# Will this change to a Trainium2 kernel pass its check?

The kernel runs 3 model parts in a row (persimmon, moonl, qwen317) on the 8 cores of one Trainium2 chip. It is written with Tile and Bass and kept as a source tree under src/, which a build step joins into one file. The check builds it, runs it in the instruction-level simulator with the race detector on, and compares the outputs with a reference. The source before the change passes.

## The change

~~~diff
--- a/src/persimmon/norm_in.py
+++ b/src/persimmon/norm_in.py
@@ -41,11 +41,12 @@
         for _ in range(n):
             last = job.pe.matmul(bank.f32, x[:, :128], x[:, :512], start=True, stop=True)
         self.warmed = job.P.tick(last)
-    def stats(self, t):
-        job, room, x = self.job, self.rooms.next(), getattr(self.job.mem, f"input{t}")
+    def stats(self, t, parts=range(4)):
+        job, x = self.job, getattr(self.job.mem, f"input{t}")
+        room = self.rooms.next() if parts.start == 0 else self.tile[t][1]
         job.touch(room.t, x)
         hold(job.dve, job.x_marks[t], room.free)
-        self.tile[t] = x, room, part_stats(job, [(i, x[:, 512 * i : 512 * i + 512]) for i in range(4)], room.t[:])
+        self.tile[t] = x, room, part_stats(job, [(i, x[:, 512 * i : 512 * i + 512]) for i in parts], room.t[:])
     def root(self, t):
         x, room, last = self.tile[t]
         self.job.touch(room.t)
--- a/src/persimmon/opening.py
+++ b/src/persimmon/opening.py
@@ -16,11 +16,12 @@
         plan.load_norm_columns(job, columns)
         tables.load_identity(job)
         plan.load_projections(job, 0)
-        tables.load(job)
+        plan.load_rows(job, self.rows)
         plan.load_tile(job, 1)
         plan.load_projections(job, 1)
+        tables.load(job)
         plan.load_tile(job, 2)
-        plan.load_rows(job, self.rows, self.angles)
+        plan.load_angles(job, self.angles)
         plan.load_own_rows(job, 0, batches[0])
         self.own = [[b.landed()] for b in batches]
         norms.constants(job)
@@ -36,21 +37,16 @@
         norm_in.columns(job, columns.landed())
         self.entry.norm(0)
         self.enter(0)
-        tables.cast_rest(job)
+        spread_rows(job, self.rows.landed(), self.angles.landed(), self.banks(2))
         measured = norm_in.measure_own(job, self.own[1])
-        self.entry.stats(1)
+        self.entry.stats(1, range(0, 2))
         normed = norm_in.norm_own(job, measured)
-        self.entry.root(1)
-        self.entry.norm(1)
-        self.entry.warm(m.banks[5], 7)
+        self.entry.stats(1, range(2, 4))
+        self.entry.warm(m.banks[5], 5)
         self.part(0, range(0, 8))
         job.touch(m.firstT1)
         marks, _ = norm_in.flip(job, m.normed1, norm_in.ROWS, m.firstT1, normed, m.banks[4:6])
         job.result([m.firstT1], marks)
-    def spread(self, vectors):
-        tables.vectors(self.job, vectors)
-        spread_rows(self.job, self.rows.landed(), self.angles.landed(), self.banks(2))
-        turn_tables(self.job)
     def arrange(self):
         marks = norm_in.arrange(self.job)
         plan.load_weights(self.job, marks[-2:])
@@ -73,20 +69,25 @@
         self.entry.flip(t, self.mem.banks[6:8])
     def projections(self, vectors):
         e = self.entry
+        turn_tables(self.job)
+        e.root(1)
+        tables.cast_rest(self.job)
+        self.part(0, range(8, 16))
+        e.norm(1)
+        self.enter(1)
+        tables.vectors(self.job, vectors)
         e.stats(2)
-        self.part(0, range(8, 16))
-        self.enter(1)
-        self.spread(vectors)
+        self.part(1, range(0, 8))
+        self.begin(0)
         e.root(2)
         e.norm(2)
-        self.begin(0)
-        self.part(1, range(0, 8))
+        self.part(1, range(8, 16))
         self.enter(2)
-        self.part(1, range(8, 16))
         self.measure(0)
         self.begin(1)
+        self.part(2, range(0, 8))
         self.finish(0)
-        self.part(2, range(0, 12))
+        self.part(2, range(8, 12))
         self.flip(0, 7)
         self.part(2, range(12, 16))
         self.arrange()
--- a/src/persimmon/plan.py
+++ b/src/persimmon/plan.py
@@ -90,15 +90,17 @@
     for j, n in enumerate("qkv"):
         w = job.ins[f"persimmon_w_{n}"].rearrange("(p k) c -> p k c", k=16)
         job.wqkv_marks[part].append(job.stream.load(m.wqkv[:, j, ks, :], w[:, ks, :]))
-def load_rows(job, batch, angles):
+def load_rows(job, batch):
     m, ins, at = job.mem, job.ins, 0
-    job.touch(m.small_rows, m.angles)
+    job.touch(m.small_rows)
     for n in ("b_q", "b_k", "b_v", "g_qn", "g_kn"):
         src = ins[f"persimmon_{n}"].rearrange("(o c) -> o c", o=1)
         batch.load(m.small_rows[:, at : at + src.shape[1]], src)
         at += src.shape[1]
+def load_angles(job, batch):
+    job.touch(job.mem.angles)
     for j, n in enumerate(("cos", "sin")):
-        angles.load(m.angles[:, j], ins[f"persimmon_{n}"].rearrange("(t p) c -> p t c", p=128))
+        batch.load(job.mem.angles[:, j], job.ins[f"persimmon_{n}"].rearrange("(t p) c -> p t c", p=128))
 def load_weights(job, after):
     m, ins, load = job.mem, job.ins, job.stream.load
     job.touch(m.wo, m.wup, m.wdn1)
--- a/src/persimmon/rotate.py
+++ b/src/persimmon/rotate.py
@@ -14,13 +14,12 @@
     hold(pe, job.ones_ready, landed, *(b.free for b in banks))
     pe.matmul(banks[0].f32, m.ones[:1, :], m.small_rows[:, :512], start=True, stop=True)
     full = job.P.tick(pe.matmul(banks[1].f32[:, :384], m.ones[:1, :], m.small_rows[:, 512:], start=True, stop=True))
-    hold(job.dve, full)
-    banks[0].free = job.V.tick(job.dve.tensor_copy(m.qkv_bias[:, :512], banks[0].f32))
     hold(job.act, full)
+    gains = m.head_gain[:].rearrange("p j e -> p (j e)")
+    job.act.activation(gains, banks[1].f32[:, 256:384], Act.Copy)
     job.act.activation(m.qkv_bias[:, 512:], banks[1].f32[:, :256], Act.Copy)
-    gains = m.head_gain[:].rearrange("p j e -> p (j e)")
-    banks[1].free = job.A.tick(job.act.activation(gains, banks[1].f32[:, 256:384], Act.Copy))
-    job.spread_marks = [banks[0].free, banks[1].free]
+    banks[0].free = banks[1].free = job.A.tick(job.act.activation(m.qkv_bias[:, :512], banks[0].f32, Act.Copy))
+    job.spread_marks = [banks[0].free]
     job.angles_landed = angles_landed
 def tables(job):
     m, pool, G = job.mem, job.pool, job.G
~~~

## Review

The change splits the norm statistics of input tile 1, moves tables.load, the row load and the row spread, gives the angle load a function of its own, and moves the copy into qkv_bias[:, :512] from the vector engine to the activation engine. This look asks how opening.py orders its calls before the change and which tiles and banks each call names.

~~~text
$ cat -n src/persimmon/opening.py | sed -n '1,80p'
1	from src.common import norms, tables
2	from src.common.stream import Batch
3	from src.persimmon import norm_in, plan
4	from src.persimmon.qkv import project
5	from src.persimmon.rotate import Rotation, clear, ones, spread_rows
6	from src.persimmon.rotate import tables as turn_tables
7	class Opening:
8	    def __init__(self, job):
9	        m = self.mem = job.mem
10	        self.job, job.x_marks, job.wqkv_marks = job, [], [[], []]
11	        batches = [Batch(job, engine, f"own_rows{half}") for half, engine in enumerate((job.sp, job.act))]
12	        columns, self.rows, self.angles = (Batch(job, job.sp, f"{n}_landed") for n in ("columns", "rows", "angles"))
13	        job.act.preload_act_table_set("natural_log_exp_and_others")
14	        plan.load_own_rows(job, 1, batches[1])
15	        plan.load_tile(job, 0)
16	        plan.load_norm_columns(job, columns)
17	        tables.load_identity(job)
18	        plan.load_projections(job, 0)
19	        tables.load(job)
20	        plan.load_tile(job, 1)
21	        plan.load_projections(job, 1)
22	        plan.load_tile(job, 2)
23	        plan.load_rows(job, self.rows, self.angles)
24	        plan.load_own_rows(job, 0, batches[0])
25	        self.own = [[b.landed()] for b in batches]
26	        norms.constants(job)
27	        ones(job)
28	        job.v_marks, job.qkT_marks = [None] * 6, [None] * 6
29	        clear(job)
30	        self.entry, self.rotation, self.sets, self.full = norm_in.Entry(job), Rotation(job), {}, {}
31	        self.flipped = self.entry.flipped
32	        self.entry.warm(m.banks[7], 8)
33	        self.entry.stats(0)
34	        self.entry.root(0)
35	        tables.cast(job)
36	        norm_in.columns(job, columns.landed())
37	        self.entry.norm(0)
38	        self.enter(0)
39	        tables.cast_rest(job)
40	        measured = norm_in.measure_own(job, self.own[1])
41	        self.entry.stats(1)
42	        normed = norm_in.norm_own(job, measured)
43	        self.entry.root(1)
44	        self.entry.norm(1)
45	        self.entry.warm(m.banks[5], 7)
46	        self.part(0, range(0, 8))
47	        job.touch(m.firstT1)
48	        marks, _ = norm_in.flip(job, m.normed1, norm_in.ROWS, m.firstT1, normed, m.banks[4:6])
49	        job.result([m.firstT1], marks)
50	    def spread(self, vectors):
51	        tables.vectors(self.job, vectors)
52	        spread_rows(self.job, self.rows.landed(), self.angles.landed(), self.banks(2))
53	        turn_tables(self.job)
54	    def arrange(self):
55	        marks = norm_in.arrange(self.job)
56	        plan.load_weights(self.job, marks[-2:])
57	        self.flipped.update(dict.fromkeys(range(3, 6), marks))
58	    def banks(self, t):
59	        return (self.mem.banks[t], self.mem.banks[3 + t]) if t < 3 else (self.mem.banks[1], self.mem.banks[3])
60	    def part(self, t, blocks):
61	        self.full[t] = project(self.job, t, self.flipped[t], *self.banks(t), blocks)
62	    def quarter(self, t, i):
63	        self.part(t, range(4 * i, 4 * i + 4))
64	    def begin(self, t):
65	        self.sets[t] = self.rotation.begin(t, self.full[t], *self.banks(t))
66	    def measure(self, t):
67	        self.rotation.measure(self.sets[t])
68	    def finish(self, t):
69	        self.rotation.finish(self.sets[t])
70	    def flip(self, t, bank):
71	        self.rotation.flip(t, self.sets[t], self.mem.banks[bank])
72	    def enter(self, t):
73	        self.entry.flip(t, self.mem.banks[6:8])
74	    def projections(self, vectors):
75	        e = self.entry
76	        e.stats(2)
77	        self.part(0, range(8, 16))
78	        self.enter(1)
79	        self.spread(vectors)
80	        e.root(2)
~~~

Opening.banks at lines 58-59 gives banks 2 and 5 for tile 2, so the earlier spread_rows would use bank 5 before the warm call and the flip of normed1 on banks 4 and 5. This look asks how norm_in.py waits on rooms, banks and marks in stats, root, norm, flip, warm and the own-row calls.

~~~text
$ cat -n src/persimmon/norm_in.py | sed -n '1,80p'
1	from concourse import mybir
2	from src.common.flip import flip_rows
3	from src.common.norms import layer_stats, part_stats
4	from src.common.order import Ring, Slot, hold
5	from src.persimmon.config import BLOCKS, EPS
6	Op, Act = mybir.AluOpType, mybir.ActivationFunctionType
7	ROWS = 48
8	ON_ACT = (2, 5, 8, 11, 14)
9	def columns(job, landed):
10	    m = job.mem
11	    job.touch(m.norm_cols16, m.norm_cols)
12	    hold(job.dve, landed)
13	    job.norm_cols_ready = job.V.tick(job.dve.tensor_copy(m.norm_cols[:], m.norm_cols16[:]))
14	def measure_own(job, arrived):
15	    m, x = job.mem, job.mem.rows1[:ROWS, :]
16	    job.touch(m.rows1, m.room)
17	    hold(job.dve, *arrived)
18	    last = part_stats(job, [(i, x[:, 512 * i : 512 * i + 512]) for i in range(4)], m.room[:ROWS, :])
19	    return layer_stats(job, last, EPS, m.room[:ROWS, :])
20	def norm_own(job, measured):
21	    m, (mean, scale, ready) = job.mem, measured
22	    job.touch(m.rows1, m.normed1, m.room)
23	    hold(job.dve, ready)
24	    return job.V.tick(job.dve.tensor_scalar(m.normed1[:], m.rows1[:ROWS, :], mean, scale, Op.subtract, Op.mult))
25	def flip(job, src, rows, out, normed, banks, each=None):
26	    m = job.mem
27	    job.touch(src, m.norm_cols)
28	    hold(job.dve, job.norm_cols_ready)
29	    hold(job.act, job.norm_cols_ready)
30	    block = lambda k: src[:].rearrange("p (c k) -> p k c", k=BLOCKS)[:, k, :]
31	    gain, bias = m.norm_cols[:, 0, :], m.norm_cols[:, 1, :]
32	    return flip_rows(job, block, rows, BLOCKS, banks, out, gain, bias, (normed, job.tables_ready), room=m.first_room, each=each)
33	class Entry:
34	    def __init__(self, job):
35	        m = job.mem
36	        self.job, self.rooms, self.tile, self.flipped = job, Ring([Slot(m.room2), Slot(m.room_b)]), {}, {}
37	    def warm(self, bank, n):
38	        job, x = self.job, self.job.mem.input0
39	        job.touch(x, bank.pair)
40	        hold(job.pe, job.x_marks[0])
41	        for _ in range(n):
42	            last = job.pe.matmul(bank.f32, x[:, :128], x[:, :512], start=True, stop=True)
43	        self.warmed = job.P.tick(last)
44	    def stats(self, t):
45	        job, room, x = self.job, self.rooms.next(), getattr(self.job.mem, f"input{t}")
46	        job.touch(room.t, x)
47	        hold(job.dve, job.x_marks[t], room.free)
48	        self.tile[t] = x, room, part_stats(job, [(i, x[:, 512 * i : 512 * i + 512]) for i in range(4)], room.t[:])
49	    def root(self, t):
50	        x, room, last = self.tile[t]
51	        self.job.touch(room.t)
52	        self.tile[t] = x, room, layer_stats(self.job, last, EPS, room.t[:])
53	    def norm(self, t):
54	        job, dve = self.job, self.job.dve
55	        x, room, (mean, scale, ready) = self.tile[t]
56	        job.touch(x, room.t)
57	        hold(dve, ready, self.warmed)
58	        room.free = job.V.tick(dve.tensor_scalar(x[:], x[:], mean, scale, Op.subtract, Op.mult))
59	    def flip(self, t, banks):
60	        job, (x, room, _) = self.job, self.tile[t]
61	        job.touch(job.mem.hT)
62	        out = job.mem.hT[:, :, 128 * t : 128 * t + 128]
63	        self.flipped[t] = []
64	        flip(job, x, 128, out, room.free, banks, self.flipped[t])
65	def arrange(job):
66	    m, marks = job.mem, []
67	    src = m.first1
68	    job.touch(m.hT)
69	    for k in range(BLOCKS):
70	        dst = m.hT[:, k, 384:].rearrange("p (t r i) -> p r t i", t=3, r=8)
71	        part = src[:, :, k, :].rearrange("p r (t i) -> p r t i", i=16)
72	        if k in ON_ACT:
73	            marks.append(job.A.tick(job.act.activation(dst, part, Act.Copy)))
74	        else:
75	            marks.append(job.V.tick(job.dve.tensor_copy(dst, part)))
76	    job.result([src], [marks[-1], marks[-2]])
77	    return marks
~~~

This look asks which engines, waits and tiles spread_rows, tables and the Rotation class in rotate.py use.

~~~text
$ cat -n src/persimmon/rotate.py | sed -n '1,80p'
1	from concourse import mybir
2	from src.common.norms import inverse_root
3	from src.common.order import Ring, hold
4	from src.persimmon.config import EPS, HEAD, SCALE, TILES, TURN
5	Op, Act = mybir.AluOpType, mybir.ActivationFunctionType
6	AX = mybir.AxisListType
7	PARTS = ((slice(0, TURN), slice(TURN, 2 * TURN), -1.0), (slice(TURN, 2 * TURN), slice(0, TURN), 1.0))
8	def ones(job):
9	    job.touch(job.mem.ones)
10	    job.ones_ready = job.V.tick(job.dve.memset(job.mem.ones[:], 1.0))
11	def spread_rows(job, landed, angles_landed, banks):
12	    m, pe = job.mem, job.pe
13	    job.touch(m.ones, m.small_rows, m.qkv_bias, m.head_gain, *(b.pair for b in banks))
14	    hold(pe, job.ones_ready, landed, *(b.free for b in banks))
15	    pe.matmul(banks[0].f32, m.ones[:1, :], m.small_rows[:, :512], start=True, stop=True)
16	    full = job.P.tick(pe.matmul(banks[1].f32[:, :384], m.ones[:1, :], m.small_rows[:, 512:], start=True, stop=True))
17	    hold(job.dve, full)
18	    banks[0].free = job.V.tick(job.dve.tensor_copy(m.qkv_bias[:, :512], banks[0].f32))
19	    hold(job.act, full)
20	    job.act.activation(m.qkv_bias[:, 512:], banks[1].f32[:, :256], Act.Copy)
21	    gains = m.head_gain[:].rearrange("p j e -> p (j e)")
22	    banks[1].free = job.A.tick(job.act.activation(gains, banks[1].f32[:, 256:384], Act.Copy))
23	    job.spread_marks = [banks[0].free, banks[1].free]
24	    job.angles_landed = angles_landed
25	def tables(job):
26	    m, pool, G = job.mem, job.pool, job.G
27	    job.touch(m.turn_a, m.turn_b, m.angles, m.head_gain)
28	    hold(pool, *job.spread_marks, job.angles_landed)
29	    cos, sin = m.angles[:, 0], m.angles[:, 1]
30	    for j, scale in ((0, SCALE), (1, 1.0)):
31	        every = lambda cut: m.head_gain[:, j, cut].unsqueeze(1).broadcast_to([128, TILES, cut.stop - cut.start])
32	        rest = slice(2 * TURN, HEAD)
33	        for to, other, sign in PARTS:
34	            pool.tensor_tensor(m.turn_a[:, :, j, to], cos, every(to), Op.mult)
35	            last = G.tick(pool.tensor_tensor(m.turn_b[:, :, j, to], sin, every(other), Op.mult))
36	            hold(pool, last)
37	            last = G.tick(pool.tensor_scalar(m.turn_b[:, :, j, to], m.turn_b[:, :, j, to], sign * scale, None, Op.mult))
38	        last = G.tick(pool.tensor_copy(m.turn_a[:, :, j, rest], every(rest)))
39	        if scale != 1.0:
40	            hold(pool, last)
41	            last = G.tick(pool.tensor_scalar(m.turn_a[:, :, j, :], m.turn_a[:, :, j, :], scale, None, Op.mult))
42	    job.turn_ready = last
43	def clear(job):
44	    m = job.mem
45	    job.touch(m.qz)
46	    for half in range(2):
47	        other = slice(64 - 64 * half, 128 - 64 * half)
48	        job.q_cleared = job.G.tick(job.pool.memset(m.qz[other, half::2, :], 0.0))
49	        hold(job.pool, job.q_cleared)
50	class Scratch:
51	    def __init__(self, m, i):
52	        self.qk, self.turned, self.squares = (getattr(m, f"{n}{i}") for n in ("qk", "turned", "squares"))
53	        self.crossed, self.qkr, self.sums = (getattr(m, f"{n}{i}") for n in ("crossed", "qkr", "qk_sums"))
54	        self.squared = self.reduced = self.summed = self.flipped = self.ready = None
55	class Rotation:
56	    def __init__(self, job):
57	        self.job, self.sets = job, Ring([Scratch(job.mem, i) for i in range(2)])
58	    def begin(self, t, full, qk_bank, v_bank):
59	        job, m, s = self.job, self.job.mem, self.sets.next()
60	        dve, act, pool = job.dve, job.act, job.pool
61	        job.touch(m.qkv_bias, m.v, m.turn_a, m.turn_b, qk_bank.pair, v_bank.pair)
62	        job.touch(s.qk, s.turned, s.squares, s.crossed)
63	        hold(dve, full, s.squared, s.summed, *job.spread_marks)
64	        flat = s.qk[:].rearrange("p h e -> p (h e)")
65	        qk = qk_bank.free = job.V.tick(dve.tensor_tensor(flat, qk_bank.f32, m.qkv_bias[:, :512], Op.add))
66	        hold(act, qk, s.reduced)
67	        s.squared = job.A.tick(act.activation(s.squares[:], s.qk[:], Act.Square))
68	        v_bank.free = job.V.tick(dve.tensor_tensor(m.v[:, t, :], v_bank.f32[:, :256], m.qkv_bias[:, 512:], Op.add))
69	        job.v_marks[t] = v_bank.free
70	        four = lambda ap: ap.rearrange("p (j h) e -> p j h e", j=2)
71	        spread = lambda ap: ap.unsqueeze(2).broadcast_to([128, 2, 4, ap.shape[-1]])
72	        hold(pool, qk, job.turn_ready, s.ready)
73	        turned = job.G.tick(pool.tensor_tensor(four(s.turned[:]), four(s.qk[:]), spread(m.turn_a[:, t]), Op.mult))
74	        for to, other, _ in PARTS:
75	            crossed = four(s.crossed[:, :, to])
76	            last = job.G.tick(pool.tensor_tensor(crossed, four(s.qk[:, :, other]), spread(m.turn_b[:, t, :, to]), Op.mult))
77	        hold(pool, turned, last)
78	        both = s.turned[:, :, : 2 * TURN]
79	        s.summed = job.G.tick(pool.tensor_tensor(both, both, s.crossed[:], Op.add))
80	        return s
~~~

norm_in.py lines 37-43 show that warm holds only x_marks[0] and not bank.free, while spread_rows at rotate.py lines 19-22 reads banks[1] on the activation engine; the first hazard is the warm matmul overwriting bank 5. Others are the moved loads, the room ring and the statistic parts. This look asks what hold, Slot and Ring in order.py do and whether anything there adds a wait on bank reuse by itself.

~~~text
$ cat -n src/common/order.py | sed -n '1,80p'
1	from typing import NamedTuple
2	class Mark(NamedTuple):
3	    sem: object
4	    n: int
5	class Clock:
6	    def __init__(self, tc, name):
7	        self.sem, self.n = tc.alloc_semaphore(name), 0
8	    def tick(self, inst):
9	        inst.then_inc(self.sem, 1)
10	        self.n += 1
11	        return Mark(self.sem, self.n)
12	    def last(self):
13	        return Mark(self.sem, self.n)
14	class Known:
15	    counts = {}
16	    @classmethod
17	    def nothing(cls):
18	        cls.counts = {}
19	def hold(engine, *marks):
20	    latest = {}
21	    for m in marks:
22	        if m is not None and m.n > Known.counts.get((id(engine), id(m.sem)), 0):
23	            if id(m.sem) not in latest or m.n > latest[id(m.sem)].n:
24	                latest[id(m.sem)] = m
25	    for key, m in latest.items():
26	        Known.counts[id(engine), key] = m.n
27	        engine.wait_ge(m.sem, m.n)
28	class Ring:
29	    def __init__(self, items):
30	        self.items, self.k = list(items), 0
31	    def next(self):
32	        self.k += 1
33	        return self.items[(self.k - 1) % len(self.items)]
34	class Slot:
35	    def __init__(self, t):
36	        self.t, self.free = t, None
~~~

The norm_in.py lines 14-52 pass parts to part_stats and then layer_stats. This look asks how norms.py places the partial statistics in the room and which marks part_stats returns.

~~~text
$ cat -n src/common/norms.py | sed -n '1,70p'
1	from concourse import mybir
2	from src.common.order import hold
3	Act = mybir.ActivationFunctionType
4	EPS = {1e-5: 0, 1e-6: 1}
5	def constants(job):
6	    job.touch(job.mem.eps)
7	    for eps, at in EPS.items():
8	        job.eps_ready = job.V.tick(job.dve.memset(job.mem.eps[:, at : at + 1], eps))
9	def inverse_root(job, out, src, scale, eps, ready, first=0):
10	    act, A = job.act, job.A
11	    job.touch(job.mem.eps)
12	    hold(act, ready, job.eps_ready)
13	    bias = job.mem.eps[first : first + out.shape[0], EPS[eps] : EPS[eps] + 1]
14	    last = A.tick(act.activation(out, src, Act.Ln, bias=bias, scale=scale))
15	    hold(act, last)
16	    return A.tick(act.activation(out, out, Act.Exp, scale=-0.5))
17	def part_stats(job, parts, room):
18	    for i, part in parts:
19	        last = job.V.tick(job.dve.bn_stats(room[:, 6 * i : 6 * i + 6], part))
20	    return last
21	def layer_stats(job, last, eps, room, first=0):
22	    dve, V = job.dve, job.V
23	    hold(dve, last)
24	    last = V.tick(dve.bn_aggr(room[:, 24:26], room[:, :24]))
25	    return room[:, 24:25], room[:, 26:27], inverse_root(job, room[:, 26:27], room[:, 25:26], 1.0, eps, last, first)
~~~

norms.py line 19 writes 6 columns per part, so split parts keep their columns. The order.py lines 19-27 show that hold emits a wait on an engine only for marks not already known. This look asks how stream.py counts loads and batches, and whether the moved loads alter a semaphore count.

~~~text
$ cat -n src/common/stream.py | sed -n '1,30p'
1	from src.common.order import Mark, hold
2	class Stream:
3	    def __init__(self, job, depth):
4	        self.job, self.depth, self.count = job, depth, 0
5	        self.sems = [job.tc.alloc_semaphore(f"load{i}") for i in range(depth)]
6	    def load(self, dst, src, after=()):
7	        sp, lap, sem = self.job.sp, self.count // self.depth, self.sems[self.count % self.depth]
8	        if lap:
9	            sp.wait_ge(sem, 16 * lap)
10	        hold(sp, *after)
11	        sp.dma_start(dst, src).then_inc(sem, 16)
12	        self.count += 1
13	        return Mark(sem, 16 * lap + 16)
14	class Batch:
15	    def __init__(self, job, engine, name):
16	        self.engine, self.sem, self.count = engine, job.tc.alloc_semaphore(name), 0
17	    def load(self, dst, src):
18	        self.engine.dma_start(dst, src).then_inc(self.sem, 16)
19	        self.count += 1
20	    def landed(self):
21	        return Mark(self.sem, 16 * self.count)
~~~

The order.py and stream.py lines do not define job.touch or job.result. This look asks where touch, result, phase steps and Known.nothing are defined and called over src.

~~~text
$ grep -rnE 'def touch|def result|Known\.nothing|def step|def phase|Stream\(|mem\.place|Bank\(' src
src/qwen317/plan.py:10:    put = mem.place
src/moonl/plan.py:18:    put = mem.place
src/common/arena.py:18:        self.banks = [Bank(self.pairs[i // 2], i % 2) for i in range(8)]
src/common/job.py:8:        Known.nothing()
src/common/job.py:15:        self.stream = Stream(self, depth=12)
src/common/job.py:36:    def touch(self, *tensors):
src/common/job.py:41:    def result(self, tensors, marks):
src/common/attend.py:8:        mem.place(f"{prefix}probs{i}", (128, 768), BF16, at + 1536 * i, phases)
src/common/attend.py:9:        mem.place(f"{prefix}probsT{i}", (128, 768), BF16, at + 3072 + 1536 * i, phases)
src/common/attend.py:10:        mem.place(f"{prefix}mixT{i}", (128, 256), BF16, at + 6144 + 512 * i, phases)
src/common/attend.py:11:    mem.place(f"{prefix}soft_room", (128, 8), F32, at + 7168, phases)
src/persimmon/plan.py:12:    put = mem.place
src/persimmon/program.py:7:    def step():
~~~

The grep pointed to job.py lines 8-41 for touch and result; warm at norm_in.py lines 37-43 does not hold on bank.free. This look asks whether touch adds a wait that would guard bank 5.

~~~text
$ cat -n src/common/job.py | sed -n '1,60p'
1	from contextlib import contextmanager
2	from src.common.arena import Arena
3	from src.common.exchange import Exchange
4	from src.common.order import Clock, Known, hold
5	from src.common.stream import Stream
6	class Job:
7	    def __init__(self, tc, ins, outs):
8	        Known.nothing()
9	        self.tc, self.nc, self.ins, self.outs = tc, tc.nc, ins, outs
10	        nc = tc.nc
11	        self.pe, self.dve, self.act, self.pool, self.sp = nc.tensor, nc.vector, nc.scalar, nc.gpsimd, nc.sync
12	        self.P, self.V, self.A, self.G = (Clock(tc, f"{n}_count") for n in ("pe", "dve", "act", "pool"))
13	        self.mem = Arena(nc)
14	        self.early, self.late = tc.alloc_semaphore("section_open"), tc.alloc_semaphore("section_result")
15	        self.stream = Stream(self, depth=12)
16	        self.exchange = Exchange(self)
17	        self.rank_on_act, self._rank = self.act.partition_id(), None
18	        self.done, self.results, self.sends = None, [], 0
19	    @property
20	    def rank(self):
21	        if self._rank is None:
22	            self._rank = self.sp.partition_id()
23	        return self._rank
24	    @contextmanager
25	    def section(self):
26	        self.done, self.results = {(self.early, 1): [], (self.late, 1): []}, []
27	        with self.tc.tile_critical(done=self.done):
28	            self.pe.nop().then_inc(self.early, 1)
29	            yield
30	            hold(self.pool, *self.results)
31	            self.pool.nop().then_inc(self.late, 1)
32	        self.done = None
33	    def send_rows(self):
34	        self.sends = self.sends % 3 + 1
35	        return getattr(self.mem, f"send{self.sends - 1}")
36	    def touch(self, *tensors):
37	        listed = self.done[self.early, 1]
38	        for t in tensors:
39	            if all(t.name != x.name for x in listed):
40	                listed.append(t[:])
41	    def result(self, tensors, marks):
42	        self.done[self.late, 1] += [t[:] for t in tensors]
43	        self.results += marks
~~~

job.py lines 36-40 show that touch only appends tensors to the list of the section, and opening.py lines 39-45 hold no matmul between the new spread position and warm. This look asks where lib/concourse names tile_critical and the race detector.

~~~text
$ grep -rnE 'tile_critical|race_detect|RaceDetect|detect_race' lib/concourse
(library or docs, not printed)
~~~

This look asks where the documentation speaks of the race detector and of critical sections.

~~~text
$ grep -rnE '[Rr]ace|tile_critical|critical' docs
(library or docs, not printed)
~~~

The documentation grep named 02-tile.md and its part on critical sections. This look asks what tile_critical does with the instructions inside it, and whether it adds waits of its own.

~~~text
$ cat -n docs/trainium-docs/programming-models/02-tile.md | sed -n '114,176p'
(library or docs, not printed)
~~~

Tile does not order the instructions of a section's body against each other, so touch cannot guard bank 5. The grep of lib/concourse named the RaceDetector class in lib/concourse/race_detector.pyi at line 112. This look asks whether its interface covers PSUM memory and engine accesses that no semaphore orders.

~~~text
$ cat -n lib/concourse/race_detector.pyi | sed -n '1,70p'
(library or docs, not printed)
~~~

The race_detector.pyi lines 44-49 showed that unordered use of one PSUM bank by two engines within one 32-partition quadrant is a race. Bank 5 is written by warm after a spread that the activation engine still reads. Does the run report that pair as the race?

## Verdict

1. The change runs spread_rows in the constructor with banks(2), which opening.py line 59 resolves to banks 2 and 5, ahead of warm(m.banks[5], 5). Before, warm (line 45) preceded spread (line 79).
2. In the new spread_rows the activation engine reads bank 5 for gains and bias and records the end in banks[1].free.
3. Entry.warm (norm_in.py 37-43) makes pe matmuls into bank 5 and holds x_marks[0] alone, already known since the first warm, so hold emits no wait (order.py 22). Between spread and warm stand measure_own, stats and norm_own on DVE and the activation engine. touch (job.py 36-40) lists tensors, and Tile does not order the section's own instructions against each other. This hazard fires: the overwrite races with the copies.
4. Statistics: split parts keep their columns and room (norms.py 19), and DVE order with the last tick covers both; closed.
5. Loads: rows and angles use own batches (stream.py 14-21), no count is shared; closed.
6. Weighed most: item 3, a data race.

Forecast: data race.

## The check

~~~text
tile_stack_persimmon_moonl_qwen317.py: 44 modules, 2400 lines
E   concourse.bass_interp.WorkerRaceCondition: Worker process crashed during simulation: 1 (exit code 1), 2 (exit code 1), 3 (exit code 1), 4 (exit code 1), 5 (exit code 1), 6 (exit code 1), 7 (exit code 1), 8 (exit code 1)
E   Worker 1 raised bass_rust.PsumBankConflict: PSUM bank conflict (core 0): Activation READ(pair2) and the earlier PE WRITE(pair2) both use PSUM bank 5, partitions 0-31, and nothing orders them: the earlier instruction is PE instruction #31 and engine Activation is only synchronized with PE instructions through #26. Two engines may not access one 2048-byte PSUM bank within the same 32-partition quadrant at the same time, reads included and whether or not their bytes overlap (here partitions 0-127 on PE and 0-127 on Activation): the bank is one single-ported RAM per partition and the hardware does not arbitrate. On trn2 the NEFF runs to completion and NRT reports TRAINIUM_NC_ERROR_TYPE_PSUM_COLLISION (NRT_EXEC_COMPLETED_WITH_ERR, code 1004), a colliding read can return corrupted data and a colliding Activation or DVE write is mostly dropped; measured for every pairing of a PE write, an Activation read or write and a DVE read or write in one block, clean across quadrants and across banks. Order the two with a semaphore wait, or put them on different banks. (neuron-cc's scheduler fence
E   Prior Instruction I-426 :  PE Matmult out=[dt.float32@pair2_set+512:[[1024, 128], [1, 512]]] in=[dt.bfloat16@timed_kernel/input0_96_set:[[2048, 128], [1, 512]], dt.bfloat16@timed_kernel/input0_96_set:[[2048, 128], [1, 128]]] start_tensor_calc=True stop_tensor_calc=True tile_size=(128, 128) tile_position=(0, 0)  update:S[pe_count]++1 layer=timed_kernel
E   Current Instruction I-401 : ACT Activation wait:S[pe_count]>=4 out=[dt.float32@timed_kernel/head_gain_134_set:[[128, 128], [1, 128]]] in=[dt.float32@pair2_set+768:[[1024, 128], [1, 128]], 0, 1, 0] func=ActivationFunctionType.Copy  layer=timed_kernel
E   Prior WRITE AP: PhysicalAccessPattern(ap=[[1024, 128], [1, 512]], offset=512, dtype=dt.float32, dynamic_ap_info=None, memref='pair2', memsetref='pair2_set', shape_register=None, bass_ap=None)
E   Current READ AP: PhysicalAccessPattern(ap=[[1024, 128], [1, 128]], offset=768, dtype=dt.float32, dynamic_ap_info=None, memref='pair2', memsetref='pair2_set', shape_register=None, bass_ap=None)
E   Prior Instruction Traceback:
E     File "test_sim_stack_persimmon_moonl_qwen317.py", line 1161, in test_tile_stack_persimmon_moonl_qwen317
E       _rtest()
E     File "test_sim_stack_persimmon_moonl_qwen317.py", line 867, in test_tile_stack_persimmon_moonl_qwen317
E       _ret = tile_stack_persimmon_moonl_qwen317_kernel(tc, ins, outs)
E     File "src/main.py:9, in tile_stack_persimmon_moonl_qwen317_kernel
E       schedule__run(common_job__Job(tc, ins, outs))
E     File "src/schedule.py:23, in schedule__run
E       opened = persimmon_program__opening(job, schedule__VECTORS)
E     File "src/persimmon/program.py:14, in persimmon_program__opening
E       first = persimmon_opening__Opening(job)
E     File "src/persimmon/opening.py:45, in __init__
E       self.entry.warm(m.banks[5], 5)
E     File "src/persimmon/norm_in.py:42, in warm
E       last = job.pe.matmul(bank.f32, x[:, :128], x[:, :512], start=True, stop=True)
E   Current Instruction Traceback:
E     File "test_sim_stack_persimmon_moonl_qwen317.py", line 1161, in test_tile_stack_persimmon_moonl_qwen317
E       _rtest()
E     File "test_sim_stack_persimmon_moonl_qwen317.py", line 867, in test_tile_stack_persimmon_moonl_qwen317
E       _ret = tile_stack_persimmon_moonl_qwen317_kernel(tc, ins, outs)
E     File "src/main.py:9, in tile_stack_persimmon_moonl_qwen317_kernel
E       schedule__run(common_job__Job(tc, ins, outs))
E     File "src/schedule.py:23, in schedule__run
E       opened = persimmon_program__opening(job, schedule__VECTORS)
E     File "src/persimmon/program.py:14, in persimmon_program__opening
E       first = persimmon_opening__Opening(job)
E     File "src/persimmon/opening.py:40, in __init__
E       persimmon_rotate__spread_rows(job, self.rows.landed(), self.angles.landed(), self.banks(2))
E     File "src/persimmon/rotate.py:19, in persimmon_rotate__spread_rows
E       job.act.activation(gains, banks[1].f32[:, 256:384], persimmon_rotate__Act.Copy)
E   (The other workers' errors are in this exception's `raised`, and on stderr.)
1 failed
~~~

## Finding the cause

The run answered yes: the detector named the warm matmul at norm_in.py line 42 and the activation read of bank 5 at rotate.py line 19, unordered. The patch adds bank.free to the hold of Entry.warm. Does the run then pass?

PsumBankConflict names pe matmul I-426 from Entry.warm (norm_in.py line 42) as the earlier write of bank 5 and the activation copy into head_gain I-401 (rotate.py line 19) as the later read. The change calls spread_rows at opening.py line 40 with banks(2), banks 2 and 5, ahead of warm(m.banks[5], 5) at line 45; before, warm came first. The activation engine waits for pe_count 4, the tick of the spread matmuls, but Entry.warm holds x_marks[0] alone and not the bank.free that spread_rows records. So the tensor engine goes straight from the spread into the warm matmuls and overwrites bank 5 before the copies have read it. The moved spread_rows call set it off.

~~~diff
--- a/src/persimmon/norm_in.py
+++ b/src/persimmon/norm_in.py
@@ -37,7 +37,7 @@
     def warm(self, bank, n):
         job, x = self.job, self.job.mem.input0
         job.touch(x, bank.pair)
-        hold(job.pe, job.x_marks[0])
+        hold(job.pe, job.x_marks[0], bank.free)
         for _ in range(n):
             last = job.pe.matmul(bank.f32, x[:, :128], x[:, :512], start=True, stop=True)
         self.warmed = job.P.tick(last)
~~~

The second warm waits for the last of the three activation copies, so bank 5 is read before it is overwritten and the conflict should go. The first warm on bank 7 has no mark and adds no wait. The check likely passes.

~~~text
tile_stack_persimmon_moonl_qwen317.py: 44 modules, 2400 lines
Relative error of output 0 in the simulator: 3.547e-03
Relative error of output 1 in the simulator: 4.986e-03
Relative error of output 2 in the simulator: 5.140e-03
1 passed
~~~

## Why

The change calls spread_rows in the constructor in opening.py with banks 2 and 5, ahead of Entry.warm on bank 5. In rotate.py the activation engine waits for the spread matmuls, copies bank 5 into head_gain and qkv_bias, and records its last copy as bank.free of both banks. Entry.warm in norm_in.py held x_marks[0] alone, so its matmuls into bank 5 were not ordered after those copies. The run reported PsumBankConflict between a warm matmul and the head_gain copy. Adding bank.free to that hold was the one edit before the check passed.

Here the warm matmuls on bank 5 failed when they followed the spread without holding bank.free; warm ahead of the spread, in the source before the change, and warm holding that mark, in the version that passed, both held.

Read before the verdict: src/persimmon/opening.py:1-80, src/persimmon/norm_in.py:1-80, src/persimmon/rotate.py:1-80, src/common/order.py:1-80, src/common/norms.py:1-70, src/common/stream.py:1-30, src/common/job.py:1-60, docs/trainium-docs/programming-models/02-tile.md:114-176, lib/concourse/race_detector.pyi:1-70.
